# Will this change to a Trainium2 kernel pass its check?

The kernel runs 3 model parts in a row (electra, cnx2, lstm) on the 8 cores of one Trainium2 chip. It is written with Tile and Bass and kept as a source tree under src/, which a build step joins into one file. The check builds it, runs it in the instruction-level simulator with the race detector on, and compares the outputs with a reference. The source before the change passes.

## The change

~~~diff
--- a/src/common/map.py
+++ b/src/common/map.py
@@ -5,7 +5,7 @@
 def place(a):
     small = a.stack(0, constants.PLAN + cnx2.CONSTS + cnx2.SHARED + lstm.CONSTS)
     weights = a.stack(small, electra.WEIGHTS)
-    assert a.stack(small, lstm.MLP) <= weights
+    assert a.stack(small, lstm.MLP + lstm.POST_ROWS) <= weights
     kept = a.stack(weights, electra.KEPT + cnx2.MAIL + cnx2.KEPT)
     state = a.stack(kept, lstm.STATE)
     bridge = a.stack(state, electra.CONSTS + electra.BRIDGE)
--- a/src/common/stream.py
+++ b/src/common/stream.py
@@ -8,7 +8,7 @@
         self.env, self.at, self.used, self.own = env, 0, {}, 0
         self.ring = [env.tc.alloc_semaphore(f"load{i}") for i in range(RING)]
     def enter(self):
-        self.used = {}
+        self.used, self.here = {}, {}
     def issue(self, s, loads, queue=None, gate=None):
         eng, marks = queue or self.env.nc.sync, []
         if gate:
@@ -29,5 +29,9 @@
             self.start(s, self.env.nc.gpsimd, load, self.env.tc.alloc_semaphore(f"pload{self.own}"), LOADED)
     def start(self, s, eng, load, sem, count):
         eng.dma_start(out=load.dst, in_=load.src).then_inc(sem, LOADED)
+        self.here.setdefault(load.name, []).append((sem, count))
         s.done_at.setdefault((sem, count), []).append(self.env.arena[load.name][:])
+    def hold(self, engine, name):
+        for sem, count in self.here.get(name, []):
+            engine.wait_ge(sem, count)
 
--- a/src/electra/back.py
+++ b/src/electra/back.py
@@ -101,9 +101,9 @@
     a, nc = env.arena, env.nc
     with section(env, "e_back") as s:
         marks, residual = mix_out(env, s)
+        for b in range(2):
+            prepare.cols(env, s, b, (3, b))
         hid = up(env, s, marks)
-        for b in range(2):
-            prepare.cols(env, s, b, (2, b))
         prepare.diagonals(env, s, 0, 0, 7)
         prepare.fold_down(env, s, 0)
         marks, y0 = down(env, s, hid, residual)
--- a/src/electra/front.py
+++ b/src/electra/front.py
@@ -71,11 +71,11 @@
     mix = a["e_mixT"]
     with section(env, "e_attend") as s:
         pe, act, dve, pool = s.pe, s.act, s.dve, s.pool
-        mail = Mail(env, "e_mix")
+        mail = env.mix_mail = Mail(env, "e_mix")
         s.lines(mail.arrived, mail.sent)
         nc.gpsimd.memset(mix[:, 0:HALO], 0.0)
         zeros = pool(nc.gpsimd.memset(mix[:, A_AT - HALO - 2:A_AT], 0.0))
-        scored, expd, normed, turned, copied, mixed, kept = {}, {}, {}, {}, {}, {}, {}
+        scored, peaked, expd, normed, turned, copied, mixed, kept = ({} for _ in range(8))
         def scores(n):
             sc, t = a.banks[n % 2], ORDER[n]
             if n >= 2:
@@ -83,20 +83,20 @@
             for i in range(2):
                 mm = nc.tensor.matmul(sc[:, i, 0:320], lhsT=a["e_qT"][:, 128 * t:128 * t + 128], rhs=a["e_kT"][:, 320 * i:320 * i + 320], start=True, stop=True)
             scored[n] = pe(mm)
+        def peak(n):
+            pe.hold(nc.vector, scored[n])
+            peaked[n] = dve(nc.vector.tensor_reduce(out=a["e_max"][:, n:n + 1], in_=a.banks[n % 2][:, :, 0:320], axis=mybir.AxisListType.XY, op=Op.max, negate=True))
         def soften(n):
-            sc, p, t = a.banks[n % 2], a["e_p"][:, n % 2, :], ORDER[n]
-            pe.hold(nc.vector, scored[n])
-            m = dve(nc.vector.tensor_reduce(out=a["e_max"][:, t:t + 1], in_=sc[:, :, 0:320], axis=mybir.AxisListType.XY, op=Op.max, negate=True))
-            dve.hold(nc.scalar, m)
+            dve.hold(nc.scalar, peaked[n])
             if n >= 2:
                 pe.hold(nc.scalar, turned[n - 2])
-            expd[n] = act(nc.scalar.activation(p.rearrange("p (i c) -> p i c", i=2), sc[:, :, 0:320], Act.Exp, bias=a["e_max"][:, t:t + 1], accum_out=a["e_sum"][:, t:t + 1]))
+            expd[n] = act(nc.scalar.activation(a["e_p"][:, n % 2, :].rearrange("p (i c) -> p i c", i=2), a.banks[n % 2][:, :, 0:320], Act.Exp,
+                                               bias=a["e_max"][:, n:n + 1], accum_out=a["e_sum"][:, n:n + 1]))
         def normalize(n):
-            p, t = a["e_p"][:, n % 2, :], ORDER[n]
+            p, total = a["e_p"][:, n % 2, :], a["e_sum"][:, n:n + 1]
             act.hold(nc.vector, expd[n])
-            r = dve(nc.vector.reciprocal(a["e_sum"][:, t:t + 1], a["e_sum"][:, t:t + 1]))
-            dve.hold(nc.vector, r)
-            normed[n] = dve(nc.vector.tensor_scalar_mul(p, p, a["e_sum"][:, t:t + 1]))
+            dve.hold(nc.vector, dve(nc.vector.reciprocal(total, total)))
+            normed[n] = dve(nc.vector.tensor_scalar_mul(p, p, total))
         def turn(n):
             p, pt, ps = a["e_p"][:, n % 2, :], a["e_pT"][:, n % 2, :, :], a.banks[2][:, n % 2, :].bitcast(BF16)
             dve.hold(nc.tensor, normed[n])
@@ -122,15 +122,19 @@
             kept[n] = dve(nc.vector.tensor_scalar(out=mix[:, at:at + 128], in0=mx, scalar1=a["e_bv32"][:], scalar2=None, op0=Op.add))
         scores(0)
         scores(1)
+        peak(0)
         soften(0)
+        peak(1)
         for n in range(TILES + 1):
             if n + 1 < TILES:
                 soften(n + 1)
+            if n + 2 < TILES:
+                scores(n + 2)
             if n < TILES:
                 normalize(n)
                 turn(n)
             if n + 2 < TILES:
-                scores(n + 2)
+                peak(n + 2)
             if n:
                 combine(n - 1)
             if n == 3:
--- a/src/electra/loads.py
+++ b/src/electra/loads.py
@@ -23,8 +23,9 @@
            Load("e_res", res[WIN - HALO:WIN, :], x[bass.ds((pid * B_ROWS + 304) % 640, HALO), :]),
            Load("e_res", res[WIN:KEEP, :], x[bass.ds(pid * A_ROWS, A_ROWS), :])]
     up = ins["electra_w_up"].rearrange("(k p) c -> p k c", p=128)
-    down = ins["electra_w_down"].rearrange("(k p) c -> p k c", p=128)
     out += [Load("e_wup", a["e_wup"][:, :, 1024 * h:1024 * h + 1024], up[:, :, 1024 * h:1024 * h + 1024]) for h in range(2)]
-    out += [Load("e_wdown", a["e_wdown"][:, 8 * h:8 * h + 8, :], down[:, 8 * h:8 * h + 8, :]) for h in range(2)]
     return out
+def third(env):
+    a, down = env.arena, env.ins["electra_w_down"].rearrange("(k p) c -> p k c", p=128)
+    return [Load("e_wdown", a["e_wdown"][:, 8 * h:8 * h + 8, :], down[:, 8 * h:8 * h + 8, :]) for h in range(2)]
 
--- a/src/lstm/layer.py
+++ b/src/lstm/layer.py
@@ -1,14 +1,14 @@
 from src.common.lines import section
 from src.common.exchange import Mail
-from src.lstm import prepare, rows
+from src.lstm import loads, prepare, rows
 from src.lstm.config import GROUP, STEPS
 from src.lstm.post import Post
 from src.lstm.recur import Recurrence
 PLAN = {
-    4: ["0.project"], 5: ["0.share_x", "0.stats"], 6: ["0.turn"], 7: ["0.up"], 8: ["0.down", "1.project"],
-    9: ["0.share_parts", "1.share_x", "1.stats"], 10: ["0.total", "1.turn"], 11: ["0.share_out", "1.up"],
+    4: ["0.project"], 5: ["0.share_x", "0.stats"], 6: ["0.turn"], 8: ["1.project"], 9: ["1.share_x", "1.stats"], 10: ["1.turn"], 11: ["0.up"],
 }
-TAIL = ["1.down", "2.project", "1.share_parts", "2.share_x", "2.stats", "2.turn", "2.up", "1.total", "1.share_out", "2.down", "2.share_parts", "2.total", "2.share_out"]
+TAIL = ["2.project", "0.down", "2.share_x", "0.share_parts", "1.up", "2.stats", "2.turn", "1.down", "1.share_parts", "2.up", "0.total", "2.down", "2.share_parts",
+        "0.share_out", "1.total", "1.share_out", "2.total", "2.share_out"]
 SENDS = ("share_x", "share_parts", "share_out")
 def run(env):
     state = [Mail(env, f"l_h{i}") for i in range(2)]
@@ -23,6 +23,7 @@
             for p in posts:
                 p.enter(s)
             rec = Recurrence(env, s, state)
+            rec.loads = env.lstm_loads = env.lstm_loads if q else loads.mlp(env)
             for i in range(GROUP * q, GROUP * q + GROUP):
                 step(env, s, rec, posts, i)
             rec.close()
@@ -55,6 +56,9 @@
             rec.mails[(i - 1) % 2].arrived.hold(e, rec.arrived[i])
     if i:
         posts[(i - 1) // GROUP].keep(i - 1)
+        n = 4 if len(rec.loads) > 7 else 1
+        gate = (rec.mails[(i - 1) % 2].arrived, rec.arrived[i]) if i in rec.arrived else None
+        env.stream.issue(s, [rec.loads.pop(0) for _ in range(min(n, len(rec.loads)))], gate=gate)
     for name in names:
         if name.split(".")[1] in SENDS:
             stage(posts, name)
@@ -70,10 +74,10 @@
             stage(posts, name)
     if i in (0, 1, 2):
         rows.turn(env, s, i)
-    if i == 3:
+    if i == 8:
         prepare.mlp_bias(env, s)
-    if i in (4, 5, 6):
-        posts[0].mark("wmup", s.pool, prepare.mlp_gain(env, s, range(4 * (i - 4), 4 * (i - 3))))
+    if i in (8, 9, 10):
+        posts[0].mark("wmup", s.pool, prepare.mlp_gain(env, s, range(4 * (i - 8), 4 * (i - 7))))
     if i in (1, 2, 7):
         g = {1: 0, 2: 1, 7: 2}[i]
         s.act.hold(nc.gpsimd, s.act.n)
--- a/src/lstm/loads.py
+++ b/src/lstm/loads.py
@@ -10,18 +10,21 @@
     return out + [Load("l_bin", a["l_bin"][:], b_in.partition_broadcast(128))]
 def w_in(env):
     src = env.ins["lstm_w_in"].rearrange("(k p) (g u) -> p k g u", p=128, g=4)[:, :, :, bass.ds(env.pid["sp"] * UNITS, UNITS)]
-    return [Load("l_win", env.arena["l_win"][:, :, g, :], src[:, :, g, :]) for g in range(4)]
+    return [Load("l_win", env.arena["l_win"][:, 6 * h:6 * h + 6, g, :], src[:, 6 * h:6 * h + 6, g, :]) for g in range(4) for h in range(2)]
 def w_back(env):
     src = env.ins["lstm_w_back"].rearrange("(r s q) (g u) -> r g q s u", r=8, s=SLOTS, q=16, g=4)[:, :, :, :, bass.ds(env.pid["sp"] * UNITS, UNITS)]
     return [Load("l_wback", env.arena["l_wback"][16 * r:16 * r + 16, :, g, :], src[r, g]) for r in range(8) for g in range(4)]
-def mlp(env):
+def mlp_small(env):
     a, ins = env.arena, env.ins
     out = columns.loads(env, "l_stage", [ins[f"lstm_{n}"] for n in ("g_m", "b_m", "b_mup")])
     out += [Load("l_bo", a["l_bo"][:], ins["lstm_b_o"].partition_broadcast(128)), Load("l_bmd", a["l_bmd"][:], ins["lstm_b_mdown"].partition_broadcast(128))]
+    return out
+def mlp(env):
+    a, ins = env.arena, env.ins
     wo = ins["lstm_w_o"].rearrange("(r s q) c -> r q s c", r=8, s=SLOTS, q=16)
-    out += [Load("l_wo", a["l_wo"][16 * r:16 * r + 16, :, :], wo[r]) for r in range(8)]
+    out = [Load("l_wo", a["l_wo"][16 * r:16 * r + 16, :, :], wo[r]) for r in range(8)]
     up = ins["lstm_w_mup"].rearrange("(k p) c -> p k c", p=128)
-    out += [Load("l_wmup", a["l_wmup"][:, 6 * h:6 * h + 6, :], up[:, 6 * h:6 * h + 6, :]) for h in range(2)]
+    out += [Load("l_wmup", a["l_wmup"][:, 3 * h:3 * h + 3, :], up[:, 3 * h:3 * h + 3, :]) for h in range(4)]
     down = ins["lstm_w_mdown"].rearrange("(m p) c -> p m c", p=128)
-    return out + [Load("l_wmdown", a["l_wmdown"][:], down)]
+    return out + [Load("l_wmdown", a["l_wmdown"][:, m, :], down[:, m, :]) for m in range(3)]
 
--- a/src/lstm/plan.py
+++ b/src/lstm/plan.py
@@ -11,9 +11,12 @@
     ("l_if", (128, 2, 2 * V), F32), ("l_o", (128, 2, V), F32), ("l_gc", (128, 2 * V), F32), ("l_m", (128, 2 * V), F32), ("l_tc", (128, V), F32),
     ("l_h", (128, V), BF16), ("l_hs", (V, 2, 128), BF16),
 ]
+POST_ROWS = [
+    ("l_y1r", (128, 3, 768), BF16), ("l_tr", (128, SLOTS, ROWS), BF16), ("l_xall", (128, 2, 8, UNITS), BF16), ("l_nT", (128, 2, SLOTS, ROWS), BF16),
+]
 POST = [
-    ("l_y1r", (128, 3, 768), BF16), ("l_tr", (128, SLOTS, ROWS), BF16), ("l_xres", (128, 2, UNITS), F32), ("l_xo", (128, 2, UNITS), F32), ("l_xs", (128, UNITS), BF16),
-    ("l_xall", (128, 8, UNITS), BF16), ("l_stats", (128, 24), F32), ("l_mv", (128, 8), F32), ("l_nx", (128, H), BF16), ("l_nT", (128, SLOTS, ROWS), BF16),
+    ("l_xres", (128, 2, UNITS), F32), ("l_xo", (128, 3, UNITS), F32), ("l_xs", (128, UNITS), BF16),
+    ("l_stats", (128, 24), F32), ("l_mv", (128, 2, 8), F32), ("l_nx", (128, H), BF16),
     ("l_hid", (128, 3, ROWS), BF16), ("l_psend", (128, H), BF16), ("l_precv", (128, 2, 8, UNITS), BF16),
     ("l_own", (128, UNITS), BF16), ("l_out", (128, 3, 8, UNITS), BF16),
 ]
--- a/src/lstm/post.py
+++ b/src/lstm/post.py
@@ -35,7 +35,7 @@
         self.s.done(self.s.pool, self.s.pool.n, "l_y1r", "l_bo", "l_xres")
     def project(self):
         a, nc, s, g = self.a, self.nc, self.s, self.g
-        ps, xo = s.take((2, 0))[:, 0:UNITS], a["l_xo"][:, g % 2, :]
+        ps, xo = s.take((2, 0))[:, 0:UNITS], a["l_xo"][:, g, :]
         self.hold("kept", nc.tensor)
         for c in range(SLOTS):
             mm = nc.tensor.matmul(ps, lhsT=a["l_tr"][:, c, :], rhs=a["l_wo"][:, weight_slot(c), :], start=c == 0, stop=c == SLOTS - 1)
@@ -55,33 +55,33 @@
         s.done(s.pool, s.pool.n, "l_xo", "l_xs", "l_bmd")
     def share_x(self):
         self.hold("xs", self.nc.gpsimd)
-        m = self.x_mail.send(self.env, self.a["l_xall"][:], self.a["l_xs"][:], "repeat", "R p f -> S p R f")
+        m = self.x_mail.send(self.env, self.a["l_xall"][:, self.g % 2, :, :], self.a["l_xs"][:], "repeat", "R p f -> S p R f")
         self.mark("xall", self.x_mail.arrived, m)
         self.s.done(self.x_mail.arrived, m, "l_xall")
         self.mark("x_sent", self.x_mail.sent, self.x_mail.sent.n)
         self.s.done(self.x_mail.sent, self.x_mail.sent.n, "l_xs")
     def stats(self):
         a, nc, s = self.a, self.nc, self.s
-        x = a["l_xall"][:].rearrange("p r f -> p (r f)")
+        x, mv = a["l_xall"][:, self.g % 2, :, :].rearrange("p r f -> p (r f)"), a["l_mv"][:, self.g % 2, :]
         self.hold("xall", nc.vector)
         for i in range(3):
             norm.row_chunk_stats(self.env, s, a["l_stats"][:], i, x[:, 512 * i:512 * i + 512])
-        m = norm.row_scale(self.env, s, a["l_stats"][:], 3, a["l_mv"][:], EPS, root="pool")
+        m = norm.row_scale(self.env, s, a["l_stats"][:], 3, mv, EPS, root="pool")
         self.mark("scale", s.pool, m)
         s.done(s.dve, s.dve.n, "l_xall", "l_stats", "l_mv")
         s.done(s.pool, m, "l_mv", "half")
     def turn(self):
         a, nc, s = self.a, self.nc, self.s
-        x = a["l_xall"][:].rearrange("p r f -> p (r f)")
+        x, mv = a["l_xall"][:, self.g % 2, :, :].rearrange("p r f -> p (r f)"), a["l_mv"][:, self.g % 2, :]
         self.hold("scale", nc.vector)
         for h in range(2):
-            m = norm.row_normal(self.env, s, a["l_nx"][:, 768 * h:768 * h + 768], x[:, 768 * h:768 * h + 768], a["l_mv"][:])
+            m = norm.row_normal(self.env, s, a["l_nx"][:, 768 * h:768 * h + 768], x[:, 768 * h:768 * h + 768], mv)
             s.dve.hold(nc.tensor, m)
             ps = s.take((2, h)).bitcast(BF16)
             for c in range(6):
                 mm = nc.tensor.transpose(ps[:, 128 * c:128 * c + 128], a["l_nx"][:, 768 * h + 128 * c:768 * h + 128 * c + 128], a["ident"][:])
             m = s.pe(mm)
-            out, src = a["l_nT"][:, 6 * h:6 * h + 6, :], ps[:, 0:768].rearrange("p (c r) -> p c r", c=6)
+            out, src = a["l_nT"][:, self.g % 2, 6 * h:6 * h + 6, :], ps[:, 0:768].rearrange("p (c r) -> p c r", c=6)
             if h == 0:
                 s.pe.hold(nc.scalar, m)
                 self.mark("nT0", s.act, s.act(nc.scalar.activation(out, src, Act.Copy)))
@@ -100,7 +100,7 @@
         for m in ms:
             ps = s.take((3, 0))[:, ROWS * m:ROWS * m + ROWS]
             for k in range(SLOTS):
-                mm = nc.tensor.matmul(ps, lhsT=a["l_wmup"][:, k, 128 * m:128 * m + 128], rhs=a["l_nT"][:, k, :], start=k == 0, stop=k == SLOTS - 1)
+                mm = nc.tensor.matmul(ps, lhsT=a["l_wmup"][:, k, 128 * m:128 * m + 128], rhs=a["l_nT"][:, self.g % 2, k, :], start=k == 0, stop=k == SLOTS - 1)
             s.pe.hold(nc.scalar, s.pe(mm))
             self.mark("hid", s.act, s.act(nc.scalar.activation(a["l_hid"][:, m, :], ps, Act.Relu, bias=a["l_bmup"][:, m:m + 1])))
             s.give((3, 0), s.act, s.act.n)
@@ -109,6 +109,7 @@
     def down(self, ns=range(3)):
         a, nc, s = self.a, self.nc, self.s
         self.hold("hid", nc.tensor)
+        self.env.stream.hold(nc.tensor, "l_wmdown")
         for e in (nc.scalar, nc.vector):
             self.hold_sent("p_sent", e)
         for n in ns:
@@ -147,7 +148,7 @@
         s.pe.hold(nc.vector, m)
         self.hold("xo", nc.vector)
         self.hold_sent("o_sent", nc.vector)
-        self.mark("own", s.dve, s.dve(nc.vector.tensor_tensor(out=a["l_own"][:], in0=ps, in1=a["l_xo"][:, g % 2, :], op=Op.add)))
+        self.mark("own", s.dve, s.dve(nc.vector.tensor_tensor(out=a["l_own"][:], in0=ps, in1=a["l_xo"][:, g, :], op=Op.add)))
         s.give((3, 0), s.dve, s.dve.n)
         s.done(s.pe, m, "l_precv", "ident", a.banks[3][:])
         s.done(s.dve, s.dve.n, "l_own", "l_xo", a.banks[3][:])
--- a/src/lstm/recur.py
+++ b/src/lstm/recur.py
@@ -60,9 +60,9 @@
         dst = a["l_hT"][:, i + 1, :].rearrange("p (k f) -> p k f", k=3)
         self.arrived[i + 1] = mail.send(env, dst, hs, "repeat", "R (k q) f -> S (R q) k f", k=3, q=16)
     def close(self):
-        s, banks = self.s, [b[:] for b in self.env.arena.banks]
+        s, banks = self.s, [b[:] for b in self.env.arena.banks[0:2]]
         s.done(s.pe, s.pe.n, "l_hT", "l_wback", "l_win", "y1t", "l_bin", "part", "l_h", "ident", *banks)
-        s.done(s.act, s.act.n, "l_if", "l_o", "l_gc", "l_tc", *banks)
+        s.done(s.act, s.act.n, "l_if", "l_o", "l_gc", "l_tc", banks[0])
         s.done(s.dve, s.dve.n, "l_if", "l_o", "l_gc", "l_m", "l_tc", "l_h", "l_hs", *banks)
         for mail in self.mails:
             if mail.arrived.n:
--- a/src/schedule.py
+++ b/src/schedule.py
@@ -18,19 +18,17 @@
     exchange.hello(env)
     env.read_core_index()
     with section(env, "stream_e") as s:
-        env.stream.issue_pool(s, eloads.rows(env) + columns.loads(env, "e_stage", eloads.vectors(env)))
+        env.stream.issue_pool(s, eloads.rows(env) + columns.loads(env, "e_stage", eloads.vectors(env)) + cloads.small(env, 0) + cloads.small(env, 1))
         env.stream.issue(s, eloads.second(env))
-    with section(env, "stream_c") as s:
-        for b in range(2):
-            env.stream.issue(s, cloads.small(env, b) + cloads.weights(env, b))
-        env.stream.issue(s, lloads.initial(env) + lloads.w_in(env) + lloads.w_back(env))
     front.transpose_x(env)
     front.project(env)
     front.attend(env)
     front.columns_of(env)
+    with section(env, "stream_c") as s:
+        env.stream.issue(s, eloads.third(env) + cloads.weights(env, 0) + cloads.weights(env, 1), gate=(env.mix_mail.arrived, 0))
     back.run(env)
-    with section(env, "stream1") as s:
-        env.stream.issue(s, lloads.mlp(env))
+    with section(env, "stream_l") as s:
+        env.stream.issue(s, lloads.initial(env) + lloads.mlp_small(env) + lloads.w_in(env) + lloads.w_back(env))
     cnx2.run_block(env, 0)
     back.store(env)
     cnx2.run_block(env, 1)
~~~

## Review

What do section, hold, done, take and give do in src/common/lines.py?

~~~text
$ cat -n src/common/lines.py | sed -n '1,43p'
1	from contextlib import contextmanager
2	class Line:
3	    def __init__(self, tc, name, step=1, fresh=False):
4	        self.sem, self.step, self.n, self.name = tc.alloc_semaphore(name, fresh=fresh), step, 0, name
5	    def __call__(self, inst):
6	        inst.then_inc(self.sem, self.step)
7	        self.n += self.step
8	        return self.n
9	    def hold(self, engine, mark):
10	        engine.wait_ge(self.sem, mark)
11	class Section:
12	    def __init__(self, env, done):
13	        self.env, self.done_at = env, done
14	        self.pe, self.act, self.dve, self.pool = env.lines
15	        self.used = list(env.lines)
16	        self.credit = {}
17	    def give(self, bank, line, mark):
18	        self.credit[bank] = (line, mark)
19	    def take(self, bank):
20	        if bank in self.credit:
21	            line, mark = self.credit[bank]
22	            line.hold(self.env.nc.tensor, mark)
23	        return self.env.arena.banks[bank[0]][:, bank[1], :]
24	    def lines(self, *more):
25	        for line in more:
26	            line.n = 0
27	            self.used.append(line)
28	        return more if len(more) > 1 else more[0]
29	    def done(self, line, mark, *names):
30	        whole = [self.env.arena[n][:] if isinstance(n, str) else self.env.arena.pair_of(n) for n in names]
31	        self.done_at.setdefault((line.sem, mark), []).extend(whole)
32	@contextmanager
33	def section(env, name):
34	    for line in env.lines:
35	        line.n = 0
36	    env.stream.enter()
37	    done = {}
38	    with env.tc.tile_critical(name=name, done=done):
39	        sec = Section(env, done)
40	        yield sec
41	        for line in sec.used:
42	            if line.n:
43	                done.setdefault((line.sem, line.n), [])
~~~

Lines 33 to 43 of src/common/lines.py show that a section is one tile_critical with a done table keyed by semaphore and count, and that line counts restart at 0 in each. What does src/lstm/layer.py open as sections, and what is its step order?

~~~text
$ cat -n src/lstm/layer.py | sed -n '1,80p'
1	from src.common.lines import section
2	from src.common.exchange import Mail
3	from src.lstm import prepare, rows
4	from src.lstm.config import GROUP, STEPS
5	from src.lstm.post import Post
6	from src.lstm.recur import Recurrence
7	PLAN = {
8	    4: ["0.project"], 5: ["0.share_x", "0.stats"], 6: ["0.turn"], 7: ["0.up"], 8: ["0.down", "1.project"],
9	    9: ["0.share_parts", "1.share_x", "1.stats"], 10: ["0.total", "1.turn"], 11: ["0.share_out", "1.up"],
10	}
11	TAIL = ["1.down", "2.project", "1.share_parts", "2.share_x", "2.stats", "2.turn", "2.up", "1.total", "1.share_out", "2.down", "2.share_parts", "2.total", "2.share_out"]
12	SENDS = ("share_x", "share_parts", "share_out")
13	def run(env):
14	    state = [Mail(env, f"l_h{i}") for i in range(2)]
15	    posts = [None]
16	    for g in range(3):
17	        posts.append(Post(env, g, posts[-1]))
18	    posts = posts[1:]
19	    for q in range(3):
20	        with section(env, f"lstm{q}") as s:
21	            for m in state:
22	                s.lines(m.arrived, m.sent)
23	            for p in posts:
24	                p.enter(s)
25	            rec = Recurrence(env, s, state)
26	            for i in range(GROUP * q, GROUP * q + GROUP):
27	                step(env, s, rec, posts, i)
28	            rec.close()
29	        if q == 0:
30	            rows.store(env)
31	    with section(env, "lstm_tail") as s:
32	        for p in posts:
33	            p.enter(s)
34	        posts[2].keep(STEPS - 1)
35	        for name in TAIL:
36	            stage(posts, name)
37	    for p in posts:
38	        p.store()
39	def stage(posts, name):
40	    g, what = name.split(".")
41	    getattr(posts[int(g)], what)()
42	def step(env, s, rec, posts, i):
43	    nc, names, rest = env.nc, PLAN.get(i, []), []
44	    if i == 0:
45	        first, rest = rows.gather(env, s)
46	        rec.bias(0)
47	        rec.gates_h(0, stop=False)
48	        for line, m in first:
49	            line.hold(nc.tensor, m)
50	        rec.ready = s.pe(rec.gates_x(0, stop=True))
51	    else:
52	        rec.gates_h(i)
53	    if i in rec.arrived:
54	        for e in (nc.vector, nc.gpsimd):
55	            rec.mails[(i - 1) % 2].arrived.hold(e, rec.arrived[i])
56	    if i:
57	        posts[(i - 1) // GROUP].keep(i - 1)
58	    for name in names:
59	        if name.split(".")[1] in SENDS:
60	            stage(posts, name)
61	    rec.cell(i)
62	    for line, m in rest:
63	        line.hold(nc.tensor, m)
64	    if i + 1 < STEPS:
65	        rec.bias(i + 1)
66	        rec.gates_x(i + 1)
67	    rec.share(i)
68	    for name in names:
69	        if name.split(".")[1] not in SENDS:
70	            stage(posts, name)
71	    if i in (0, 1, 2):
72	        rows.turn(env, s, i)
73	    if i == 3:
74	        prepare.mlp_bias(env, s)
75	    if i in (4, 5, 6):
76	        posts[0].mark("wmup", s.pool, prepare.mlp_gain(env, s, range(4 * (i - 4), 4 * (i - 3))))
77	    if i in (1, 2, 7):
78	        g = {1: 0, 2: 1, 7: 2}[i]
79	        s.act.hold(nc.gpsimd, s.act.n)
80	        posts[g].residual()
~~~

Lines 19 to 36 of src/lstm/layer.py show four sections, three for the steps and lstm_tail; in the diff, step issues the loads of rec.loads inside the first three. The hazards to close so far are the wait in down on l_wmdown and the gate at count 0. What are the shapes of the groups in src/lstm/plan.py, and where do POST, MLP, STATE and CONSTS list the tiles that the change moves?

~~~text
$ grep -rnE . src/lstm/plan.py
1:from src.common.arena import BF16, F32
2:from src.lstm.config import BATCH, CT, H, MID, ROWS, SLOTS, STEPS, UNITS, V
3:RECUR = [("l_win", (128, SLOTS, 4, UNITS), BF16), ("l_wback", (128, SLOTS, 4, UNITS), BF16)]
4:MLP = [("l_wmup", (128, SLOTS, MID), BF16), ("l_wmdown", (128, 3, H), BF16), ("l_wo", (128, SLOTS, UNITS), BF16)]
5:CONSTS = [
6:    ("l_bin", (128, 4, UNITS), BF16), ("l_bo", (128, UNITS), BF16), ("l_bmd", (128, UNITS), BF16), ("l_stage", (27, 128), BF16),
7:    ("l_col", (128, 27), F32), ("l_colb", (128, 27), BF16), ("l_bmup", (128, 3), F32),
8:]
9:STATE = [
10:    ("l_h0", (BATCH, H), BF16), ("l_h0p", (BATCH, H), BF16), ("l_c0", (128, V), BF16), ("l_hT", (128, STEPS + 1, SLOTS * BATCH), BF16),
11:    ("l_if", (128, 2, 2 * V), F32), ("l_o", (128, 2, V), F32), ("l_gc", (128, 2 * V), F32), ("l_m", (128, 2 * V), F32), ("l_tc", (128, V), F32),
12:    ("l_h", (128, V), BF16), ("l_hs", (V, 2, 128), BF16),
13:]
14:POST = [
15:    ("l_y1r", (128, 3, 768), BF16), ("l_tr", (128, SLOTS, ROWS), BF16), ("l_xres", (128, 2, UNITS), F32), ("l_xo", (128, 2, UNITS), F32), ("l_xs", (128, UNITS), BF16),
16:    ("l_xall", (128, 8, UNITS), BF16), ("l_stats", (128, 24), F32), ("l_mv", (128, 8), F32), ("l_nx", (128, H), BF16), ("l_nT", (128, SLOTS, ROWS), BF16),
17:    ("l_hid", (128, 3, ROWS), BF16), ("l_psend", (128, H), BF16), ("l_precv", (128, 2, 8, UNITS), BF16),
18:    ("l_own", (128, UNITS), BF16), ("l_out", (128, 3, 8, UNITS), BF16),
19:]
~~~

The plan lists l_precv with two slots while l_xo goes to three and TAIL now puts 0.total just ahead of 2.down and 2.share_parts. A remote write of group 2 into slot 0 of l_precv before 0.total has read it is thus a candidate. What holds and sends does src/lstm/post.py show?

~~~text
$ cat -n src/lstm/post.py | sed -n '1,80p'
1	from concourse import bass, mybir
2	from concourse.alu_op_type import AluOpType as Op
3	from src.common import norm
4	from src.common.arena import BF16
5	from src.common.exchange import Mail
6	from src.lstm.config import BATCH, EPS, H, ROWS, SLOTS, UNITS, weight_slot
7	Act = mybir.ActivationFunctionType
8	class Post:
9	    def __init__(self, env, g, before):
10	        self.env, self.g, self.a, self.nc, self.before = env, g, env.arena, env.nc, before
11	        self.x_mail, self.p_mail, self.o_mail = (Mail(env, f"l_{n}{g}") for n in ("x", "p", "o"))
12	        self.marks, self.s = {}, None
13	    def enter(self, s):
14	        self.s, self.marks = s, {}
15	        for m in (self.x_mail, self.p_mail, self.o_mail):
16	            s.lines(m.arrived, m.sent)
17	    def mark(self, key, line, m):
18	        self.marks[key] = (line, m)
19	    def hold(self, key, engine):
20	        if key in self.marks:
21	            line, m = self.marks[key]
22	            line.hold(engine, m)
23	    def hold_sent(self, key, engine):
24	        if self.before:
25	            self.before.hold(key, engine)
26	    def keep(self, step):
27	        a, i = self.a, step % 4
28	        src = a["l_hT"][:, step + 1, :].rearrange("p (c b) -> p c b", b=BATCH)
29	        self.mark("kept", self.s.dve, self.s.dve(self.nc.vector.tensor_copy(out=a["l_tr"][:, :, BATCH * i:BATCH * i + BATCH], in_=src)))
30	        self.s.done(self.s.dve, self.s.dve.n, "l_tr", "l_hT")
31	    def residual(self):
32	        a, g = self.a, self.g
33	        src = a["l_y1r"][:, g, bass.ds(self.env.pid["pool"] % 4 * UNITS, UNITS)]
34	        self.mark("xres", self.s.pool, self.s.pool(self.nc.gpsimd.tensor_tensor(out=a["l_xres"][:, g % 2, :], in0=src, in1=a["l_bo"][:], op=Op.add)))
35	        self.s.done(self.s.pool, self.s.pool.n, "l_y1r", "l_bo", "l_xres")
36	    def project(self):
37	        a, nc, s, g = self.a, self.nc, self.s, self.g
38	        ps, xo = s.take((2, 0))[:, 0:UNITS], a["l_xo"][:, g % 2, :]
39	        self.hold("kept", nc.tensor)
40	        for c in range(SLOTS):
41	            mm = nc.tensor.matmul(ps, lhsT=a["l_tr"][:, c, :], rhs=a["l_wo"][:, weight_slot(c), :], start=c == 0, stop=c == SLOTS - 1)
42	        m = s.pe(mm)
43	        s.pe.hold(nc.vector, m)
44	        self.hold("xres", nc.vector)
45	        x = s.dve(nc.vector.tensor_tensor(out=xo, in0=ps, in1=a["l_xres"][:, g % 2, :], op=Op.add))
46	        s.give((2, 0), s.dve, x)
47	        s.dve.hold(nc.gpsimd, x)
48	        self.hold_sent("x_sent", nc.gpsimd)
49	        c = s.pool(nc.gpsimd.tensor_copy(out=a["l_xs"][:], in_=xo))
50	        self.mark("xs", s.pool, c)
51	        s.pool.hold(nc.gpsimd, c)
52	        self.mark("xo", s.pool, s.pool(nc.gpsimd.tensor_tensor(out=xo, in0=xo, in1=a["l_bmd"][:], op=Op.add)))
53	        s.done(s.pe, m, "l_tr", "l_wo", a.banks[2][:])
54	        s.done(s.dve, x, "l_xres", "l_xo", a.banks[2][:])
55	        s.done(s.pool, s.pool.n, "l_xo", "l_xs", "l_bmd")
56	    def share_x(self):
57	        self.hold("xs", self.nc.gpsimd)
58	        m = self.x_mail.send(self.env, self.a["l_xall"][:], self.a["l_xs"][:], "repeat", "R p f -> S p R f")
59	        self.mark("xall", self.x_mail.arrived, m)
60	        self.s.done(self.x_mail.arrived, m, "l_xall")
61	        self.mark("x_sent", self.x_mail.sent, self.x_mail.sent.n)
62	        self.s.done(self.x_mail.sent, self.x_mail.sent.n, "l_xs")
63	    def stats(self):
64	        a, nc, s = self.a, self.nc, self.s
65	        x = a["l_xall"][:].rearrange("p r f -> p (r f)")
66	        self.hold("xall", nc.vector)
67	        for i in range(3):
68	            norm.row_chunk_stats(self.env, s, a["l_stats"][:], i, x[:, 512 * i:512 * i + 512])
69	        m = norm.row_scale(self.env, s, a["l_stats"][:], 3, a["l_mv"][:], EPS, root="pool")
70	        self.mark("scale", s.pool, m)
71	        s.done(s.dve, s.dve.n, "l_xall", "l_stats", "l_mv")
72	        s.done(s.pool, m, "l_mv", "half")
73	    def turn(self):
74	        a, nc, s = self.a, self.nc, self.s
75	        x = a["l_xall"][:].rearrange("p r f -> p (r f)")
76	        self.hold("scale", nc.vector)
77	        for h in range(2):
78	            m = norm.row_normal(self.env, s, a["l_nx"][:, 768 * h:768 * h + 768], x[:, 768 * h:768 * h + 768], a["l_mv"][:])
79	            s.dve.hold(nc.tensor, m)
80	            ps = s.take((2, h)).bitcast(BF16)
~~~

What do the lines of down, share_parts, total and share_out wait for, and which slot of l_precv do they use?

~~~text
$ cat -n src/lstm/post.py | sed -n '81,160p'
81	            for c in range(6):
82	                mm = nc.tensor.transpose(ps[:, 128 * c:128 * c + 128], a["l_nx"][:, 768 * h + 128 * c:768 * h + 128 * c + 128], a["ident"][:])
83	            m = s.pe(mm)
84	            out, src = a["l_nT"][:, 6 * h:6 * h + 6, :], ps[:, 0:768].rearrange("p (c r) -> p c r", c=6)
85	            if h == 0:
86	                s.pe.hold(nc.scalar, m)
87	                self.mark("nT0", s.act, s.act(nc.scalar.activation(out, src, Act.Copy)))
88	                s.give((2, 0), s.act, s.act.n)
89	            else:
90	                s.pe.hold(nc.vector, m)
91	                self.mark("nT1", s.dve, s.dve(nc.vector.tensor_copy(out=out, in_=src)))
92	                s.give((2, 1), s.dve, s.dve.n)
93	        s.done(s.pe, s.pe.n, "l_nx", "ident", a.banks[2][:])
94	        s.done(s.act, s.act.n, "l_nT", a.banks[2][:])
95	        s.done(s.dve, s.dve.n, "l_nT", "l_nx", "l_mv", "l_xall", a.banks[2][:])
96	    def up(self, ms=range(3)):
97	        a, nc, s = self.a, self.nc, self.s
98	        for key in ("nT0", "nT1", "wmup"):
99	            self.hold(key, nc.tensor)
100	        for m in ms:
101	            ps = s.take((3, 0))[:, ROWS * m:ROWS * m + ROWS]
102	            for k in range(SLOTS):
103	                mm = nc.tensor.matmul(ps, lhsT=a["l_wmup"][:, k, 128 * m:128 * m + 128], rhs=a["l_nT"][:, k, :], start=k == 0, stop=k == SLOTS - 1)
104	            s.pe.hold(nc.scalar, s.pe(mm))
105	            self.mark("hid", s.act, s.act(nc.scalar.activation(a["l_hid"][:, m, :], ps, Act.Relu, bias=a["l_bmup"][:, m:m + 1])))
106	            s.give((3, 0), s.act, s.act.n)
107	        s.done(s.pe, s.pe.n, "l_nT", "l_wmup", a.banks[3][:])
108	        s.done(s.act, s.act.n, "l_hid", "l_bmup", a.banks[3][:])
109	    def down(self, ns=range(3)):
110	        a, nc, s = self.a, self.nc, self.s
111	        self.hold("hid", nc.tensor)
112	        for e in (nc.scalar, nc.vector):
113	            self.hold_sent("p_sent", e)
114	        for n in ns:
115	            bank = ((3, 1), (2, 0), (2, 1))[n]
116	            ps = s.take(bank)
117	            for m in range(3):
118	                mm = nc.tensor.matmul(ps, lhsT=a["l_hid"][:, m, :], rhs=a["l_wmdown"][:, m, 512 * n:512 * n + 512], start=m == 0, stop=m == 2)
119	            m = s.pe(mm)
120	            out = a["l_psend"][:, 512 * n:512 * n + 512]
121	            if n == 1:
122	                s.pe.hold(nc.scalar, m)
123	                self.mark(f"part{n}", s.act, s.act(nc.scalar.activation(out, ps, Act.Copy)))
124	                s.give(bank, s.act, s.act.n)
125	            else:
126	                s.pe.hold(nc.vector, m)
127	                self.mark(f"part{n}", s.dve, s.dve(nc.vector.tensor_copy(out=out, in_=ps)))
128	                s.give(bank, s.dve, s.dve.n)
129	        s.done(s.pe, s.pe.n, "l_hid", "l_wmdown", a.banks[2][:], a.banks[3][:])
130	        s.done(s.act, s.act.n, "l_psend", a.banks[2][:])
131	        s.done(s.dve, s.dve.n, "l_psend", a.banks[2][:], a.banks[3][:])
132	    def share_parts(self):
133	        for n in range(3):
134	            self.hold(f"part{n}", self.nc.gpsimd)
135	        m = self.p_mail.send(self.env, self.a["l_precv"][:, self.g % 2, :, :], self.a["l_psend"][:], "rearrange", "R p (S f) -> S p R f")
136	        self.mark("precv", self.p_mail.arrived, m)
137	        self.s.done(self.p_mail.arrived, m, "l_precv")
138	        self.mark("p_sent", self.p_mail.sent, self.p_mail.sent.n)
139	        self.s.done(self.p_mail.sent, self.p_mail.sent.n, "l_psend")
140	    def total(self):
141	        a, nc, s, g = self.a, self.nc, self.s, self.g
142	        ps = s.take((3, 0))[:, 0:UNITS]
143	        self.hold("precv", nc.tensor)
144	        for r in range(8):
145	            mm = nc.tensor.matmul(ps, lhsT=a["ident"][:], rhs=a["l_precv"][:, g % 2, r, :], start=r == 0, stop=r == 7)
146	        m = s.pe(mm)
147	        s.pe.hold(nc.vector, m)
148	        self.hold("xo", nc.vector)
149	        self.hold_sent("o_sent", nc.vector)
150	        self.mark("own", s.dve, s.dve(nc.vector.tensor_tensor(out=a["l_own"][:], in0=ps, in1=a["l_xo"][:, g % 2, :], op=Op.add)))
151	        s.give((3, 0), s.dve, s.dve.n)
152	        s.done(s.pe, m, "l_precv", "ident", a.banks[3][:])
153	        s.done(s.dve, s.dve.n, "l_own", "l_xo", a.banks[3][:])
154	    def share_out(self):
155	        self.hold("own", self.nc.gpsimd)
156	        m = self.o_mail.send(self.env, self.a["l_out"][:, self.g, :, :], self.a["l_own"][:], "repeat", "R p f -> S p R f")
157	        self.s.done(self.o_mail.arrived, m, "l_out")
158	        self.mark("o_sent", self.o_mail.sent, self.o_mail.sent.n)
159	        self.s.done(self.o_mail.sent, self.o_mail.sent.n, "l_own")
160	    def store(self):
~~~

The sends of post.py go through Mail of src/common/exchange.py. Does Mail.send carry a handshake that orders the remote write behind the readers on the receiving core?

~~~text
$ grep -rnE . src/common/exchange.py
1:from src.common.lines import Line, section
2:ARRIVED = 16
3:class Mail:
4:    def __init__(self, env, name):
5:        self.arrived = Line(env.tc, f"{name}_in", ARRIVED, fresh=True)
6:        self.sent = Line(env.tc, f"{name}_out", env.nc.gpsimd.remote_dma_broadcast_local_sem_inc)
7:    def send(self, env, dst, src, kind, pattern, **sizes):
8:        env.nc.gpsimd.remote_dma_broadcast_einops(dst, src, self.arrived.sem, self.sent.sem, sizes=sizes or None, **{kind: pattern})
9:        self.arrived.n += ARRIVED
10:        self.sent.n += self.sent.step
11:        return self.arrived.n
12:def hello(env):
13:    a = env.arena
14:    with section(env, "hello") as s:
15:        mail = Mail(env, "hello")
16:        s.lines(mail.arrived, mail.sent)
17:        m = mail.send(env, a["hello"][:].rearrange("p (r f) -> p r f", f=1), a["half"][0:1, 0:1], "repeat", "R p f -> S p R f")
18:        s.done(mail.arrived, m, "hello")
19:        s.done(mail.sent, mail.sent.n, "half")
~~~

Lines 7 to 11 of exchange.py show that Mail.send issues one broadcast without a handshake, and lines 135 and 145 of post.py use slot g % 2 of l_precv, so slot 0 serves groups 0 and 2. In src/electra/back.py, which PSUM banks do mix_out and up take, and can prepare.cols in bank (3, b) run ahead of up without a lost wait?

~~~text
$ cat -n src/electra/back.py | sed -n '1,80p'
1	from concourse import mybir
2	from concourse.alu_op_type import AluOpType as Op
3	from src.cnx2 import prepare
4	from src.common import norm, tables
5	from src.common.arena import BF16
6	from src.common.exchange import Mail
7	from src.common.lines import section
8	from src.electra.config import A_ROWS, B_ROWS, D, EPS, HALO, HEADS, KEEP, WIN
9	Act = mybir.ActivationFunctionType
10	HALF = D // 2
11	GROUP = 4
12	def rows_norm(env, s, parts, residual, wait):
13	    nc, a = env.nc, env.arena
14	    t, nx, dve = a["e_t"], a["e_nx"], s.dve
15	    wait()
16	    for h in range(2):
17	        s.pe.hold(nc.vector, parts[h][1])
18	        m = dve(nc.vector.tensor_tensor(out=t[:, HALF * h:HALF * h + HALF], in0=parts[h][0], in1=residual[:, HALF * h:HALF * h + HALF], op=Op.add))
19	        dve.hold(nc.vector, m)
20	        norm.row_chunk_stats(env, s, a["e_stats"], h, t[:, HALF * h:HALF * h + HALF])
21	    m = norm.row_scale(env, s, a["e_stats"], 2, a["e_mv"][:], EPS)
22	    dve.hold(nc.vector, m)
23	    return [norm.row_normal(env, s, nx[:, 128 * k:128 * k + 128], t[:, 128 * k:128 * k + 128], a["e_mv"]) for k in range(4)]
24	def mix_out(env, s):
25	    nc, a, vec, x1 = env.nc, env.arena, env.arena["e_vec"], env.arena["e_x1"]
26	    pe, pool = s.pe, s.pool
27	    tables.warm(env, s, Act.Sqrt)
28	    ready = pool(nc.gpsimd.tensor_tensor(out=x1[:], in0=a["e_res"][:], in1=vec[:, 0, :], op=Op.add))
29	    bias = pool(nc.gpsimd.tensor_tensor(out=a["e_bias"][:], in0=vec[:, 2, :], in1=vec[:, 3, :], op=Op.add))
30	    parts = []
31	    for half in range(2):
32	        ps = a.banks[0][0:KEEP, half, 0:HALF]
33	        for h in range(HEADS):
34	            mm = nc.tensor.matmul(ps, lhsT=a["e_mixR"][:, h, :], rhs=a["e_wo"][:, h, HALF * half:HALF * half + HALF], start=h == 0, stop=h == HEADS - 1)
35	        parts.append((ps, pe(mm)))
36	    marks = rows_norm(env, s, parts, x1, lambda: pool.hold(nc.vector, ready))
37	    s.dve.hold(nc.gpsimd, marks[-1])
38	    m = pool(nc.gpsimd.tensor_tensor(out=x1[:], in0=a["e_nx"][:], in1=vec[:, 1, :], op=Op.mult))
39	    pool.hold(nc.gpsimd, m)
40	    return marks, pool(nc.gpsimd.tensor_tensor(out=x1[:], in0=x1[:], in1=a["e_bias"][:], op=Op.add))
41	def up(env, s, marks):
42	    nc, a, ident, col, pe, act, dve = env.nc, env.arena, env.arena["ident"], env.arena["col_a"], s.pe, s.act, s.dve
43	    evac = []
44	    for k in range(4):
45	        ps = a.banks[1 + k // 2][:, k % 2, :].bitcast(BF16)[:, 0:KEEP]
46	        dve.hold(nc.tensor, marks[k])
47	        m = pe(nc.tensor.transpose(ps, a["e_nx"][:, 128 * k:128 * k + 128], ident[0:KEEP, 0:KEEP]))
48	        if k % 2:
49	            pe.hold(nc.scalar, m)
50	            evac.append((act, act(nc.scalar.activation(a["e_nT"][:, k, :], ps, Act.Identity, bias=col[:, 4 + k:5 + k], scale=col[:, k:k + 1]))))
51	        else:
52	            pe.hold(nc.vector, m)
53	            evac.append((dve, dve(nc.vector.tensor_scalar(out=a["e_nT"][:, k, :], in0=ps, scalar1=col[:, k:k + 1], scalar2=col[:, 4 + k:5 + k], op0=Op.mult, op1=Op.add))))
54	    tables.warm(env, s, Act.Gelu_apprx_tanh)
55	    for line, m in evac:
56	        line.hold(nc.tensor, m)
57	    done = []
58	    for g in range(4):
59	        bank = a.banks[(3, 3, 1, 1)[g]][:, g % 2, :]
60	        for i in range(GROUP):
61	            m, ps = GROUP * g + i, bank[:, 128 * i:128 * i + KEEP]
62	            nc.tensor.matmul(ps, lhsT=a["e_brow"][:, 128 * m:128 * m + 128], rhs=a["ones"][:, 0:KEEP], start=True, stop=False)
63	            for k in range(4):
64	                mm = nc.tensor.matmul(ps, lhsT=a["e_wup"][:, k, 128 * m:128 * m + 128], rhs=a["e_nT"][:, k, :], start=False, stop=k == 3)
65	        mark = pe(mm)
66	        pe.hold(nc.scalar, mark)
67	        src = bank.rearrange("p (i c) -> p i c", i=GROUP)[:, :, 0:KEEP]
68	        done.append(act(nc.scalar.activation(a["e_hid"][:, GROUP * g:GROUP * g + GROUP, :], src, Act.Gelu_apprx_tanh)))
69	    tables.warm(env, s, Act.Sqrt)
70	    return done
71	def down(env, s, hid, residual):
72	    nc, a, vec, pe, pool = env.nc, env.arena, env.arena["e_vec"], s.pe, s.pool
73	    parts = []
74	    for half in range(2):
75	        ps = a.banks[0][0:KEEP, half, 0:HALF]
76	        for k in range(16):
77	            if half == 0 and k % GROUP == 0:
78	                s.act.hold(nc.tensor, hid[k // GROUP])
79	            mm = nc.tensor.matmul(ps, lhsT=a["e_hid"][:, k, :], rhs=a["e_wdown"][:, k, HALF * half:HALF * half + HALF], start=k == 0, stop=k == 15)
80	        parts.append((ps, pe(mm)))
~~~

What does src/cnx2/prepare.py do in cols, which holds does it carry, and what does it list as done?

~~~text
$ grep -rnE . src/cnx2/prepare.py
1:from concourse.alu_op_type import AluOpType as Op
2:from src.cnx2.config import CH, COL, COLS, KT, MT, TAPS
3:from src.common import columns, fold
4:from src.common.views import repeat, spread
5:def cols(env, s, b, bank):
6:    nc, a, col = env.nc, env.arena, env.arena[f"c_col{b}"]
7:    held, bank = bank, s.take(bank)
8:    s.dve.hold(nc.tensor, s.dve.n)
9:    s.act.hold(nc.tensor, s.act.n)
10:    m = columns.turn(env, s, f"c_stage{b}", COLS, bank, f"c_col{b}", f"c_colb{b}")
11:    s.give(held, s.dve, m)
12:    s.dve.hold(nc.vector, m)
13:    last = s.dve(nc.vector.tensor_tensor(out=a[f"c_lsb{b}"][:], in0=col[:, COL["ls"]:COL["ls"] + KT], in1=col[:, COL["b_down"]:COL["b_down"] + KT], op=Op.mult))
14:    s.done(s.pe, s.pe.n, f"c_stage{b}", "ident", bank)
15:    s.done(s.dve, last, f"c_col{b}", f"c_colb{b}", f"c_lsb{b}", bank)
16:    return last
17:def diagonals(env, s, b, first, last, line=None):
18:    nc, a, colb = env.nc, env.arena, env.arena[f"c_colb{b}"]
19:    line, eng = (s.pool, nc.gpsimd) if line is s.pool else (s.dve, nc.vector)
20:    for j in range(first, last):
21:        out = a[f"c_diag{b}"][:, KT * j:KT * j + KT, :]
22:        m = line(eng.tensor_tensor(out=out, in0=repeat(a["ident"][:], KT), in1=spread(colb[:, KT * j:KT * j + KT], 128), op=Op.mult))
23:    s.done(line, m, f"c_diag{b}", f"c_colb{b}", "ident")
24:    return m
25:def fold_up(env, s, b, bank):
26:    a, col = env.arena, env.arena[f"c_col{b}"]
27:    w = a[f"c_wup{b}"]
28:    m = fold.bias(env, s, w, KT, MT, a[f"c_colb{b}"][:, COL["b"]:COL["b"] + KT], col[:, COL["b_up"]:COL["b_up"] + MT], a[f"c_bup{b}"][:], bank)
29:    s.pe.hold(env.nc.vector, s.pe.n)
30:    m = fold.gain(env, s, w, col[:, COL["g"]:COL["g"] + KT], range(KT))
31:    s.done(s.pe, s.pe.n, f"c_wup{b}", f"c_colb{b}", bank)
32:    s.done(s.dve, m, f"c_wup{b}", f"c_bup{b}", f"c_col{b}", bank)
33:    return m
34:def fold_down(env, s, b):
35:    nc, a = env.nc, env.arena
36:    for m in range(MT):
37:        w = a[f"c_wdown{b}"][:, m, :]
38:        last = s.pool(nc.gpsimd.tensor_tensor(out=w, in0=w, in1=a[f"c_lsrow{b}"][:], op=Op.mult))
39:    s.done(s.pool, last, f"c_wdown{b}", f"c_lsrow{b}")
40:    return last
~~~

The evac waits of back.py lines 55 and 56 cover bank (3, b). What do mlp_gain and mlp_bias of src/lstm/prepare.py read and hold, now that they run at steps 8 to 10 and the loads come in the step sections?

~~~text
$ grep -rnE . src/lstm/prepare.py
1:from src.common import columns, fold
2:from src.common.arena import BF16
3:from src.lstm.config import BATCH, CT, SLOTS, V, weight_slot
4:def initial(env, s, bank, free):
5:    nc, a = env.nc, env.arena
6:    free[0].hold(nc.tensor, free[1])
7:    ps, h0 = bank.bitcast(BF16), a["l_h0p"][:].rearrange("b (s c) -> b s c", s=SLOTS)
8:    m = s.pool(nc.gpsimd.tensor_copy(out=h0.rearrange("b s (r q) -> b s r q", r=8), in_=a["l_h0"][:].rearrange("b (r s q) -> b s r q", r=8, q=16)))
9:    s.done(s.pool, m, "l_h0", "l_h0p")
10:    s.pool.hold(nc.tensor, m)
11:    for c in range(SLOTS):
12:        mm = nc.tensor.transpose(ps[:, BATCH * c:BATCH * c + BATCH], h0[:, weight_slot(c), :], a["ident"][0:BATCH, 0:BATCH])
13:    m = s.pe(mm)
14:    s.pe.hold(nc.vector, m)
15:    s.dve(nc.vector.tensor_copy(out=a["l_hT"][:, 0, :], in_=ps[:, 0:SLOTS * BATCH]))
16:    last = s.dve(nc.vector.tensor_copy(out=a["l_gc"][:, V:2 * V], in_=a["l_c0"][:]))
17:    s.done(s.pe, m, "l_h0p", "ident", bank)
18:    s.done(s.dve, last, "l_hT", "l_gc", "l_c0", bank)
19:    return last
20:def mlp_bias(env, s):
21:    nc, a, col = env.nc, env.arena, env.arena["l_col"]
22:    bank = s.take((3, 1))
23:    m = columns.turn(env, s, "l_stage", 27, bank, "l_col", "l_colb")
24:    s.dve.hold(nc.tensor, m)
25:    s.dve.hold(nc.vector, m)
26:    m = fold.bias(env, s, a["l_wmup"], SLOTS, 3, a["l_colb"][:, 12:24], col[:, 24:27], a["l_bmup"][:], bank)
27:    s.give((3, 1), s.dve, m)
28:    s.done(s.pe, s.pe.n, "l_stage", "ident", "l_wmup", "l_colb", bank)
29:    s.done(s.dve, m, "l_bmup", "l_col", "l_colb", bank)
30:    s.dve.hold(nc.gpsimd, m)
31:def mlp_gain(env, s, ks):
32:    m = fold.gain(env, s, env.arena["l_wmup"], env.arena["l_col"], ks, s.pool)
33:    s.done(s.pool, m, "l_wmup", "l_col")
34:    return m
~~~

Lines 26 to 30 of src/lstm/prepare.py order mlp_gain behind the bias matmuls. In src/lstm/recur.py, what does a step's h send wait for, since that send ordered the older 0.total at step 10 across cores?

~~~text
$ cat -n src/lstm/recur.py | sed -n '38,70p'
38	        s.pe.hold(nc.scalar, self.ready)
39	        s.act(nc.scalar.activation(gc[:, 0:V], ps[:, 2 * V:3 * V], Act.Tanh))
40	        m = s.act(nc.scalar.activation(iff, ps[:, 0:2 * V], Act.Sigmoid))
41	        s.act.hold(nc.vector, m)
42	        p = s.dve(nc.vector.tensor_tensor(out=m2[:], in0=iff, in1=gc[:], op=Op.mult))
43	        self.read[i] = s.act(nc.scalar.activation(o, ps[:, 3 * V:4 * V], Act.Sigmoid))
44	        s.dve.hold(nc.vector, p)
45	        u = s.dve(nc.vector.tensor_tensor(out=gc[:, V:2 * V], in0=m2[:, 0:V], in1=m2[:, V:2 * V], op=Op.add))
46	        s.dve.hold(nc.scalar, u)
47	        t = s.act(nc.scalar.activation(a["l_tc"][:], gc[:, V:2 * V], Act.Tanh))
48	        s.act.hold(nc.vector, t)
49	        self.updated[i] = s.dve(nc.vector.tensor_tensor(out=a["l_h"][:], in0=o, in1=a["l_tc"][:], op=Op.mult))
50	    def share(self, i):
51	        env, s, nc, a = self.env, self.s, self.env.nc, self.env.arena
52	        pt, hs, mail = a.banks[1][0:V, i % 2, :].bitcast(BF16)[:, 0:128], a["l_hs"][:, i % 2, :], self.mails[i % 2]
53	        s.dve.hold(nc.tensor, self.updated[i])
54	        m = s.pe(nc.tensor.transpose(pt, a["l_h"][:], a["ident"][:]))
55	        s.pe.hold(nc.vector, m)
56	        if i - 2 in self.copied:
57	            mail.sent.hold(nc.vector, mail.sent.n)
58	        self.copied[i] = s.dve(nc.vector.tensor_copy(out=hs, in_=pt))
59	        s.dve.hold(nc.gpsimd, self.copied[i])
60	        dst = a["l_hT"][:, i + 1, :].rearrange("p (k f) -> p k f", k=3)
61	        self.arrived[i + 1] = mail.send(env, dst, hs, "repeat", "R (k q) f -> S (R q) k f", k=3, q=16)
62	    def close(self):
63	        s, banks = self.s, [b[:] for b in self.env.arena.banks]
64	        s.done(s.pe, s.pe.n, "l_hT", "l_wback", "l_win", "y1t", "l_bin", "part", "l_h", "ident", *banks)
65	        s.done(s.act, s.act.n, "l_if", "l_o", "l_gc", "l_tc", *banks)
66	        s.done(s.dve, s.dve.n, "l_if", "l_o", "l_gc", "l_m", "l_tc", "l_h", "l_hs", *banks)
67	        for mail in self.mails:
68	            if mail.arrived.n:
69	                s.done(mail.arrived, mail.arrived.n, "l_hT")
70	                s.done(mail.sent, mail.sent.n, "l_hs")
~~~

Does any line of src/ other than post.py read or write l_precv, or add a barrier or handshake that could order group 2 behind the readers of group 0?

~~~text
$ grep -rnE 'l_precv|barrier|handshake|p_mail|p_sent|release=' src
src/lstm/plan.py:17:    ("l_hid", (128, 3, ROWS), BF16), ("l_psend", (128, H), BF16), ("l_precv", (128, 2, 8, UNITS), BF16),
src/lstm/post.py:11:        self.x_mail, self.p_mail, self.o_mail = (Mail(env, f"l_{n}{g}") for n in ("x", "p", "o"))
src/lstm/post.py:15:        for m in (self.x_mail, self.p_mail, self.o_mail):
src/lstm/post.py:113:            self.hold_sent("p_sent", e)
src/lstm/post.py:135:        m = self.p_mail.send(self.env, self.a["l_precv"][:, self.g % 2, :, :], self.a["l_psend"][:], "rearrange", "R p (S f) -> S p R f")
src/lstm/post.py:136:        self.mark("precv", self.p_mail.arrived, m)
src/lstm/post.py:137:        self.s.done(self.p_mail.arrived, m, "l_precv")
src/lstm/post.py:138:        self.mark("p_sent", self.p_mail.sent, self.p_mail.sent.n)
src/lstm/post.py:139:        self.s.done(self.p_mail.sent, self.p_mail.sent.n, "l_psend")
src/lstm/post.py:145:            mm = nc.tensor.matmul(ps, lhsT=a["ident"][:], rhs=a["l_precv"][:, g % 2, r, :], start=r == 0, stop=r == 7)
src/lstm/post.py:152:        s.done(s.pe, m, "l_precv", "ident", a.banks[3][:])
~~~

The grep over src/ printed l_precv in plan.py line 17 and in post.py lines 135, 137, 145 and 152, and no barrier, handshake or release. The lines of schedule.py and of the gate at count 0 were not opened. Does the check report the unordered pair on l_precv?

## Verdict

1. The change moves 0.down, 0.share_parts and 0.total from steps 8 to 10 into TAIL, delays and moves loads, gives l_xo three slots and doubles l_xall, l_nT and l_mv. l_precv keeps two slots (plan.py 17), picked by g % 2 (post.py 135, 145): groups 0 and 2 share slot 0.
2. Before, 0.total ran at step 10. PE then issued the h gates of step 11, and the later h sends (recur.py 53 to 61) had to reach every core before 2.project, so no core could send group 2's parts before slot 0 was read.
3. Now TAIL has 1.share_parts, 2.up, 0.total, 2.down, 2.share_parts. A sender's 2.share_parts waits for its own 2.down (post.py 134), behind its own 0.total on PE. That needs the receiver's 0.share_parts and 2.share_x, both sent before the receiver's 0.total. Mail.send (exchange.py 8) has no handshake. A fast core's write can meet a slow core's PE read at line 145. This weighs most and likely fires.
4. Closed: bank (3, b) by the evac waits (back.py 55, 56); l_wmup by the pool hold (prepare.py 30) and mark; l_wmdown by section edges, since each down is in TAIL; l_xall slot 0 by later h sends; l_psend by p_sent.
5. Open, weighed lower: the gate at count 0 in stream_c, and the placement of cnx2 stages, whose lines were not read.

Forecast: data race.

## The check

~~~text
tile_stack_electra_cnx2_lstm.py: 35 modules, 1454 lines
E   concourse.bass_interp.WorkerRaceCondition: Worker process crashed during simulation: 1 (exit code 1), 2 (exit code 1), 3 (exit code 1), 4 (exit code 1), 5 (exit code 1), 6 (exit code 1), 7 (exit code 1), 8 (exit code 1)
E   Worker 1 raised bass_rust.RaceCondition: Multi-core race on timed_kernel/l_precv_217: prior op issued by core 0, current op issued by core 4 (detected on core 0)
E   WRITE(timed_kernel/l_precv_217) without proper synchronization with prior op READ(timed_kernel/l_precv_217) which is core 0 PE instruction #1979, but this WRITE is only synchronized with core 0 PE instructions through #1881.
E   Prior Instruction I-3634 :  PE Matmult out=[dt.float32@pair3_set:[[1024, 128], [1, 192]]] in=[dt.bfloat16@timed_kernel/l_precv_217_set+768:[[3072, 128], [1, 192]], dt.bfloat16@timed_kernel/ident_96_set:[[128, 128], [1, 128]]] start_tensor_calc=False stop_tensor_calc=False tile_size=(128, 128) tile_position=(0, 0)  layer=timed_kernel
E   Current Instruction I-3664 :  PL RemoteDMABroadcastHostgenTriggerAnt wait:S[dve]>=244 out=[dt.bfloat16@timed_kernel/l_precv_217_set:[[3072, 128], [1, 1536]]] in=[dt.bfloat16@timed_kernel/l_psend_216_set:[[1536, 128], [1, 1536]]] contiguous_bytes=384 remote_sem=194 remote_sem_name=l_p2_in local_sem_update=SyncUpdate(sync_type='semaphore', id=195, ant_name='l_p2_out', update_mode='sem-add-imm', update_value=16, update_reg=None) src_stride_d=384 src_stride_i=262144 src_stride_j=0 dst_stride_s=384 dst_stride_i=262144 dst_stride_j=0 dim_i=128 dim_j=1 dst_shared=False cce=0 cce_dtype=0 replica_group_size=8 port_peer_only=False  layer=timed_kernel
E   Prior READ AP: PhysicalAccessPattern(ap=[[3072, 128], [1, 192]], offset=768, dtype=dt.bfloat16, dynamic_ap_info=None, memref='timed_kernel/l_precv_217', memsetref='timed_kernel/l_precv_217_set', shape_register=None, bass_ap=None)
E   Current WRITE AP: PhysicalAccessPattern(ap=[[3072, 128], [1, 192]], offset=768, dtype=dt.bfloat16, dynamic_ap_info=None, memref='timed_kernel/l_precv_217', memsetref='timed_kernel/l_precv_217_set', shape_register=None, bass_ap=None)
E   Shadow view of prior READ:1838
E   Shadow view of current WRITE:1838
E   Prior Instruction Traceback:
E     File "test_sim_stack_electra_cnx2_lstm.py", line 1161, in test_tile_stack_electra_cnx2_lstm
E       _rtest()
E     File "test_sim_stack_electra_cnx2_lstm.py", line 867, in test_tile_stack_electra_cnx2_lstm
E       _ret = tile_stack_electra_cnx2_lstm_kernel(tc, ins, outs)
E     File "src/main.py:13, in tile_stack_electra_cnx2_lstm_kernel
E       schedule__run(common_env__Env(tc, ins, outs))
E     File "src/schedule.py:35, in schedule__run
E       lstm_layer__run(env)
E     File "src/lstm/layer.py:37, in lstm_layer__run
E       lstm_layer__stage(posts, name)
E     File "src/lstm/layer.py:42, in lstm_layer__stage
E       getattr(posts[int(g)], what)()
E     File "src/lstm/post.py:146, in total
E       mm = nc.tensor.matmul(ps, lhsT=a["ident"][:], rhs=a["l_precv"][:, g % 2, r, :], start=r == 0, stop=r == 7)
E   Current Instruction Traceback:
E     File "test_sim_stack_electra_cnx2_lstm.py", line 1161, in test_tile_stack_electra_cnx2_lstm
E       _rtest()
E     File "test_sim_stack_electra_cnx2_lstm.py", line 867, in test_tile_stack_electra_cnx2_lstm
E       _ret = tile_stack_electra_cnx2_lstm_kernel(tc, ins, outs)
E     File "src/main.py:13, in tile_stack_electra_cnx2_lstm_kernel
E       schedule__run(common_env__Env(tc, ins, outs))
E     File "src/schedule.py:35, in schedule__run
E       lstm_layer__run(env)
E     File "src/lstm/layer.py:37, in lstm_layer__run
E       lstm_layer__stage(posts, name)
E     File "src/lstm/layer.py:42, in lstm_layer__stage
E       getattr(posts[int(g)], what)()
E     File "src/lstm/post.py:136, in share_parts
E       m = self.p_mail.send(self.env, self.a["l_precv"][:, self.g % 2, :, :], self.a["l_psend"][:], "rearrange", "R p (S f) -> S p R f")
E     File "src/common/exchange.py:8, in send
E       env.nc.gpsimd.remote_dma_broadcast_einops(dst, src, self.arrived.sem, self.sent.sem, sizes=sizes or None, **{kind: pattern})
E     File "concourse/bass.py", line 830, in remote_dma_broadcast_einops
E   (The other workers' errors are in this exception's `raised`, and on stderr.)
1 failed
~~~

## Finding the cause

The check answered that it does: the message names core 4's write of l_precv, with remote semaphore l_p2_in, against core 0's PE read of l_precv, with core 0's PE known only through instruction 1881 and the read at 1979. Does a third slot of l_precv remove the pair without touching the new TAIL order?

The message names a READ of l_precv by PE in total (post.py 146) on core 0 and a WRITE by core 4's broadcast in share_parts (post.py 136), with remote semaphore l_p2_in. Group 2 writes slot 2 % 2 = 0, which 0.total reads. The new TAIL puts 0.total behind 2.up and just ahead of 2.down and 2.share_parts. Core 4 sends group 2 once its own 2.down is done, which needs core 0's 0.share_parts and 2.share_x, both sent before core 0's 0.total. Mail.send carries no handshake, so core 0's PE is known only through instruction 1881, and the read is 1979. Before, the h sends after step 10 gave that order. The moved PLAN and TAIL entries set it off; l_xo got a third slot, l_precv did not.

~~~diff
--- a/src/lstm/plan.py
+++ b/src/lstm/plan.py
@@ -17,7 +17,7 @@
 POST = [
     ("l_xres", (128, 2, UNITS), F32), ("l_xo", (128, 3, UNITS), F32), ("l_xs", (128, UNITS), BF16),
     ("l_stats", (128, 24), F32), ("l_mv", (128, 2, 8), F32), ("l_nx", (128, H), BF16),
-    ("l_hid", (128, 3, ROWS), BF16), ("l_psend", (128, H), BF16), ("l_precv", (128, 2, 8, UNITS), BF16),
+    ("l_hid", (128, 3, ROWS), BF16), ("l_psend", (128, H), BF16), ("l_precv", (128, 3, 8, UNITS), BF16),
     ("l_own", (128, UNITS), BF16), ("l_out", (128, 3, 8, UNITS), BF16),
 ]
 
--- a/src/lstm/post.py
+++ b/src/lstm/post.py
@@ -133,7 +133,7 @@
     def share_parts(self):
         for n in range(3):
             self.hold(f"part{n}", self.nc.gpsimd)
-        m = self.p_mail.send(self.env, self.a["l_precv"][:, self.g % 2, :, :], self.a["l_psend"][:], "rearrange", "R p (S f) -> S p R f")
+        m = self.p_mail.send(self.env, self.a["l_precv"][:, self.g, :, :], self.a["l_psend"][:], "rearrange", "R p (S f) -> S p R f")
         self.mark("precv", self.p_mail.arrived, m)
         self.s.done(self.p_mail.arrived, m, "l_precv")
         self.mark("p_sent", self.p_mail.sent, self.p_mail.sent.n)
@@ -143,7 +143,7 @@
         ps = s.take((3, 0))[:, 0:UNITS]
         self.hold("precv", nc.tensor)
         for r in range(8):
-            mm = nc.tensor.matmul(ps, lhsT=a["ident"][:], rhs=a["l_precv"][:, g % 2, r, :], start=r == 0, stop=r == 7)
+            mm = nc.tensor.matmul(ps, lhsT=a["ident"][:], rhs=a["l_precv"][:, g, r, :], start=r == 0, stop=r == 7)
         m = s.pe(mm)
         s.pe.hold(nc.vector, m)
         self.hold("xo", nc.vector)
~~~

The kernel likely passes: each group then writes and reads its own slot of l_precv, so the named pair is gone. POST likely still fits under the assert in map.py, since l_y1r, l_tr, l_xall and l_nT left it. A second fault behind this one is possible but was not found in the lines read.

~~~text
tile_stack_electra_cnx2_lstm.py: 35 modules, 1454 lines
Relative error of output 0 in the simulator: 4.167e-03
Relative error of output 1 in the simulator: 5.289e-03
Relative error of output 2 in the simulator: 6.185e-03
1 passed
~~~

The fix was run again with one part left out at a time (lines of the changed kernel):
- src/lstm/plan.py:20: needed; without it: E   IndexError: index 2 for dimension 1 is out of range [0, 2) for [128, 2, 8, 192]. Note bass does not support negative indexing.
- src/lstm/post.py:136: needed; without it: E   concourse.bass_interp.WorkerRaceCondition: Worker process crashed during simulation: 1 (exit code 1), 2 (exit code 1), 3 (exit code 1), 4 (exit code 1), 5 (exit code 1), 6 (exit code 1), 7 (exit c
- src/lstm/post.py:146: needed; without it: E   AssertionError: relative error 2.816234e-01 > 2e-2 in output 2

## Why

The new TAIL in src/lstm/layer.py runs 0.total just ahead of 2.down and 2.share_parts, while l_precv kept two slots picked by g % 2, so groups 0 and 2 shared slot 0. The check reported a RaceCondition: core 4's broadcast with l_p2_in (post.py 136) wrote bytes that core 0's PE reads in total (post.py 146), synchronized only through PE instruction 1881, while the read is 1979. With three slots indexed by g and the new TAIL kept, the kernel passed; putting back line 136 alone brought a WorkerRaceCondition again, though its cut-off message names no tensor. In these versions the slot shared by groups 0 and 2 held with 0.total at step 10, ahead of the h send of step 11, and failed with 0.total in TAIL just ahead of 2.down, where one slot per group held.

Read before the verdict: src/common/lines.py:1-43, src/lstm/layer.py:1-80, src/lstm/post.py:1-80, src/lstm/post.py:81-160, src/electra/back.py:1-80, src/lstm/recur.py:38-70.
